# Will this change to a Trainium2 kernel pass its check?

The kernel runs 3 model parts in a row (tinystar, lstm, stablelm) on the 8 cores of one Trainium2 chip. It is written with Tile and Bass and kept as a source tree under src/, which a build step joins into one file. The check builds it, runs it in the instruction-level simulator with the race detector on, and compares the outputs with a reference. The source before the change passes.

## The change

~~~diff
--- a/src/duet.py
+++ b/src/duet.py
@@ -55,22 +55,22 @@
     def pieces(self):
         low, high = (0, 1), (2, 3)
         return (
-            (self.second_drive, self.pump(2), self.drive(1, low), self.turn(3)),
-            (self.drive(1, high), self.own_inputs, self.columns, self.pump(2), self.drive(2, low), self.turn(3)),
-            (self.product(0), self.first_rows, self.pump(2), self.drive(2, high), self.turned_rows(0), self.turn(2)),
-            (self.statistics, self.pump(2), self.drive(3, (0, 1, 2)), self.turn(2)),
-            (self.own_columns, self.pump(2), self.qkv(0), self.drive(3, (3,)), self.turn(2)),
-            (self.pump(2), self.qkv(1), self.product(1), self.rotate, self.turn(2)),
-            (self.queries, self.decode.prepare, self.pump(2), self.scores(0), self.turned_rows(1), self.scores(1), self.rows(0, 1),
+            (self.second_drive, self.pump(3), self.drive(1, low), self.turn(4)),
+            (self.drive(1, high), self.own_inputs, self.columns, self.pump(3), self.drive(2, low), self.turn(2)),
+            (self.product(0), self.first_rows, self.pump(2), self.drive(2, high), self.turned_rows(0), self.turn(4)),
+            (self.statistics, self.pump(3), self.drive(3, (0, 1, 2)), self.turn(2)),
+            (self.own_columns, self.pump(3), self.qkv(0), self.drive(3, (3,))),
+            (self.pump(3), self.qkv(1), self.product(1), self.rotate),
+            (self.queries, self.decode.prepare, self.scores(0), self.pump(3), self.turned_rows(1), self.scores(1), self.rows(0, 1),
              self.weigh(0), self.weigh(1)),
-            (self.pump(2), self.product(2), self.scores(2), self.spread(0), self.spread(1), self.scores(3), self.rows(2, 3), self.mixed(0),
-             self.weigh(2), self.weigh(3), self.mixed(1), self.turned_rows(2)),
+            (self.pump(4), self.scores(2), self.scores(3), self.rows(2, 3), self.spread(0), self.spread(1), self.weigh(2), self.weigh(3),
+             self.qkv(2), self.mixed(0), self.mixed(1), self.spread(2), self.spread(3)),
         )
     def sends(self):
         ls, sl, gather = self.ls, self.sl, self.exchange.gather
         rows = lambda i: lambda: self.outputs.rows(self.exchange, ls, i)
         tokens, store = lambda: self.outputs.tokens(self.exchange, ls), self.outputs
-        return ((), (), (lambda: gather(sl.x[:], ls.first[:]),), (), (rows(0),), (), (rows(1), lambda: store.store_rows(0)), (rows(2), tokens))
+        return ((), (), (lambda: gather(sl.x[:], ls.first[:]),), (), (rows(0),), (), (rows(1), lambda: store.store_rows(0)), (tokens,))
     def run(self, outputs):
         self.outputs = outputs
         lanes, arena, c, ls, sl = self.lanes, self.arena, self.c, self.ls, self.sl
@@ -87,10 +87,11 @@
                 with Section(lanes, "centre") as s:
                     heads.turned(s, arena, c, sl)
         self.mix()
-        outputs.rows(self.exchange, ls, 3)
-        outputs.store_tokens()
         for half in range(2):
             self.exchange.gather(sl.mixall[half][:].rearrange("p r u b -> p r (u b)"), sl.mixt[half][:].rearrange("p u b -> p (u b)"))
+        for i in range(2, 4):
+            outputs.rows(self.exchange, ls, i)
+        outputs.store_tokens()
         for i in range(1, 4):
             outputs.store_rows(i)
         with Section(lanes, "warm") as s:
@@ -105,21 +106,19 @@
     def mix(self):
         d = self.decode
         with Section(self.lanes, "mix") as s:
-            self.stream.pump(s, len(self.stream.loads) - self.stream.sent)
             d.take(s, 0)
             d.take(s, 1)
-            self.product(3)(s)
             d.new_weights(s, 0)
-            d.spread(s, 2)
-            self.qkv(2)(s)
             d.finish(s, 0)
-            d.spread(s, 3)
             d.mix(s, 2)
             d.mix(s, 3)
-            self.turned_rows(3)(s)
+            self.product(2)(s)
             d.new_weights(s, 1)
             d.take(s, 2)
             d.take(s, 3)
             d.finish(s, 1)
+            self.turned_rows(2)(s)
+            self.product(3)(s)
+            self.turned_rows(3)(s)
             s.sp.wait(s.dve, s.dve.n)
 
--- a/src/lstm/cell.py
+++ b/src/lstm/cell.py
@@ -26,7 +26,7 @@
         for k in range(KT):
             last = nc.tensor.matmul(gate(arena, i, t, q), lhsT=p.w_back[:, k, q * P:(q + 1) * P], rhs=state[:, k, :],
                                     start=i + t == 0 and q in (IN, OUT) and k == 0, stop=k == KT - 1, skip_group_check=True)
-            if (q, k) in ((IN, 0), (CELL, KT - 1), (OUT, KT - 1)):
+            if q >= CELL and k == KT - 1:
                 counts.append(s.pe.mark(last))
     s.done(s.pe, p.w_back, arena.pairs[i % 2])
     s.give(p.w_back.name, s.pe)
--- a/src/lstm/steps.py
+++ b/src/lstm/steps.py
@@ -11,20 +11,16 @@
             warm(s, arena, 4, c.ident[:], p.w_back[:, 0, :], 8)
             s.done(s.pe, c.ident)
             cell.drive(s, arena, c, p, 0, (0, 1, 2), (0,))
-            first = most = s.pe.n
+            most = s.pe.n
             cell.drive(s, arena, c, p, 0, (3,), (0,))
             ready = s.pe.n
             s.done(s.pe, state)
         else:
             state = p.state[(n - 1) // 2]
-            first, most, ready = cell.back(s, arena, p, i, t, state[:, (n - 1) % 2])
+            most, ready = cell.back(s, arena, p, i, t, state[:, (n - 1) % 2])
             s.hand(s.pe, state)
         cell.advance(s, arena, p, i, t, most, ready)
-        if n:
-            s.early(s.sp, p.send[1 - t])
-            s.done(s.pe, p.send[1 - t])
-        else:
-            s.sp.wait(s.pe, first)
+        s.sp.wait(s.dve, s.dve.n)
         for piece in pieces:
             piece(s)
     exchange.gather(p.state[i][:, t], p.send[t][:])
--- a/src/schedule.py
+++ b/src/schedule.py
@@ -33,7 +33,7 @@
         for load in loads:
             load.over(slots[slot])
     return [*first, *second[:3], w_back, w_in, h0a, h0b, b_in, w_own, *second[3:], c0, b_row, *keys[:12], *w_q, *w_k, *keys[12:],
-            *values[:10], *w_v, *values[10:], *w_o]
+            *values[:8], *w_v, *values[8:], *w_o]
 def run(tc, ins, outs):
     nc = tc.nc
     arena, lanes = Arena(nc), Lanes(tc, DMAS)
--- a/src/tinystar/layers.py
+++ b/src/tinystar/layers.py
@@ -14,5 +14,5 @@
         if l == 0:
             ffn.run(lanes, arena, c, p, l, stream, exchange, (1, 2, 1))
         else:
-            ffn.run(lanes, arena, c, p, l, stream, exchange, (2, 2, 0), y, tail, lambda s: keys.turn(s, 12))
+            ffn.run(lanes, arena, c, p, l, stream, exchange, (2, 2, 0), y, tail, lambda s: keys.turn(s, 14))
 
~~~

## Review

The change touches duet.py, lstm/cell.py, lstm/steps.py, schedule.py and tinystar/layers.py. How does duet.py order its pieces, pumps, spreads and products before the change?

~~~text
$ cat -n src/duet.py | sed -n '1,80p'
1	from src.common import norm
2	from src.common.order import Section
3	from src.common.types import Act
4	from src.common.warm import warm
5	from src.lstm import cell, project, start, steps
6	from src.stablelm import attend, heads, load, output
7	class Duet:
8	    def __init__(self, lanes, arena, c, ls, sl, keys, stream, exchange, ins, vectors):
9	        self.lanes, self.arena, self.c, self.ls, self.sl, self.stream, self.exchange = lanes, arena, c, ls, sl, stream, exchange
10	        self.keys, self.decode = keys, attend.Decode(lanes.nc, arena, c, sl)
11	        self.own, self.vectors, self.ins = lanes.dma(), vectors, ins
12	    def turn(self, n):
13	        return lambda s: self.keys.turn(s, n)
14	    def pump(self, n):
15	        return lambda s: self.stream.pump(s, n)
16	    def drive(self, i, quarters, step=(0, 1)):
17	        return lambda s: cell.drive(s, self.arena, self.c, self.ls, i, quarters, step)
18	    def second_drive(self, s):
19	        self.drive(0, range(4), (1,))(s)
20	    def columns(self, s):
21	        load.columns(s, self.arena, self.c, self.sl, 4)
22	    def warm(self, n):
23	        def piece(s):
24	            warm(s, self.arena, 5, self.c.ident[:], self.ls.w_back[:, 0, :], n)
25	            s.done(s.pe, self.c.ident)
26	        return piece
27	    def own_inputs(self, s):
28	        project.own_columns(s, self.c, self.ls, s.dve)
29	    def product(self, i):
30	        return lambda s: project.product(s, self.arena, self.c, self.ls, i, 7)
31	    def turned_rows(self, i):
32	        return lambda s: project.turned(s, self.arena, self.c, self.ls, i, 7)
33	    def first_rows(self, s):
34	        project.first_rows(s, self.arena, self.c, self.ls, 6)
35	    def statistics(self, s):
36	        heads.statistics(s, self.sl)
37	    def own_columns(self, s):
38	        load.own_input(s, self.c, self.sl, self.own)
39	    def qkv(self, part):
40	        return lambda s: heads.project(s, self.arena, self.c, self.sl, part)
41	    def rotate(self, s):
42	        heads.rotate(s, self.sl)
43	    def queries(self, s):
44	        heads.spread(s, self.arena, self.c, self.sl, self.decode)
45	    def scores(self, g):
46	        return lambda s: self.decode.scores(s, g)
47	    def rows(self, *groups):
48	        return lambda s: self.decode.rows(s, *groups)
49	    def weigh(self, g):
50	        return lambda s: self.decode.weigh(s, g)
51	    def spread(self, g):
52	        return lambda s: self.decode.spread(s, g)
53	    def mixed(self, g):
54	        return lambda s: self.decode.mix(s, g)
55	    def pieces(self):
56	        low, high = (0, 1), (2, 3)
57	        return (
58	            (self.second_drive, self.pump(2), self.drive(1, low), self.turn(3)),
59	            (self.drive(1, high), self.own_inputs, self.columns, self.pump(2), self.drive(2, low), self.turn(3)),
60	            (self.product(0), self.first_rows, self.pump(2), self.drive(2, high), self.turned_rows(0), self.turn(2)),
61	            (self.statistics, self.pump(2), self.drive(3, (0, 1, 2)), self.turn(2)),
62	            (self.own_columns, self.pump(2), self.qkv(0), self.drive(3, (3,)), self.turn(2)),
63	            (self.pump(2), self.qkv(1), self.product(1), self.rotate, self.turn(2)),
64	            (self.queries, self.decode.prepare, self.pump(2), self.scores(0), self.turned_rows(1), self.scores(1), self.rows(0, 1),
65	             self.weigh(0), self.weigh(1)),
66	            (self.pump(2), self.product(2), self.scores(2), self.spread(0), self.spread(1), self.scores(3), self.rows(2, 3), self.mixed(0),
67	             self.weigh(2), self.weigh(3), self.mixed(1), self.turned_rows(2)),
68	        )
69	    def sends(self):
70	        ls, sl, gather = self.ls, self.sl, self.exchange.gather
71	        rows = lambda i: lambda: self.outputs.rows(self.exchange, ls, i)
72	        tokens, store = lambda: self.outputs.tokens(self.exchange, ls), self.outputs
73	        return ((), (), (lambda: gather(sl.x[:], ls.first[:]),), (), (rows(0),), (), (rows(1), lambda: store.store_rows(0)), (rows(2), tokens))
74	    def run(self, outputs):
75	        self.outputs = outputs
76	        lanes, arena, c, ls, sl = self.lanes, self.arena, self.c, self.ls, self.sl
77	        start.send_inputs(ls, self.exchange)
78	        with Section(lanes, "start_state") as s:
79	            start.start_state(s, arena, c, ls)
80	            c.table(s, Act.Exp)
~~~

The rest of duet.py, up to line 124, holds run and mix. In what order do mix, product(3), the rows and the mixt gathers stand in the old source?

~~~text
$ cat -n src/duet.py | sed -n '80,124p'
80	            c.table(s, Act.Exp)
81	            load.small(s, self.ins, sl, self.vectors)
82	            self.keys.turn(s, 6)
83	        for n, (pieces, sends) in enumerate(zip(self.pieces(), self.sends())):
84	            steps.run(lanes, arena, c, ls, n, self.exchange, pieces, sends)
85	            if n == 3:
86	                norm.power(lanes, c, sl, self.exchange.cc.last_trigger)
87	                with Section(lanes, "centre") as s:
88	                    heads.turned(s, arena, c, sl)
89	        self.mix()
90	        outputs.rows(self.exchange, ls, 3)
91	        outputs.store_tokens()
92	        for half in range(2):
93	            self.exchange.gather(sl.mixall[half][:].rearrange("p r u b -> p r (u b)"), sl.mixt[half][:].rearrange("p u b -> p (u b)"))
94	        for i in range(1, 4):
95	            outputs.store_rows(i)
96	        with Section(lanes, "warm") as s:
97	            warm(s, arena, 0, self.c.ident[:], sl.w[2][:, 0:2, :], 5)
98	            s.done(s.pe, sl.w[2], self.c.ident)
99	        for half in range(2):
100	            output.run(lanes, arena, sl, half)
101	            rows = slice(half * 64, half * 64 + 64)
102	            self.exchange.to_first(sl.y2all[half][rows], sl.y2[half][rows], lambda r: sl.y2all[half][rows, r, :])
103	        for half in range(2):
104	            outputs.store_last(sl.y2all[half], half)
105	    def mix(self):
106	        d = self.decode
107	        with Section(self.lanes, "mix") as s:
108	            self.stream.pump(s, len(self.stream.loads) - self.stream.sent)
109	            d.take(s, 0)
110	            d.take(s, 1)
111	            self.product(3)(s)
112	            d.new_weights(s, 0)
113	            d.spread(s, 2)
114	            self.qkv(2)(s)
115	            d.finish(s, 0)
116	            d.spread(s, 3)
117	            d.mix(s, 2)
118	            d.mix(s, 3)
119	            self.turned_rows(3)(s)
120	            d.new_weights(s, 1)
121	            d.take(s, 2)
122	            d.take(s, 3)
123	            d.finish(s, 1)
124	            s.sp.wait(s.dve, s.dve.n)
~~~

duet.py imports Section from common/order.py, the likely home of its marks. What do done, early, hand, give, claim and sp.wait do to the counts?

~~~text
$ cat -n src/common/order.py | sed -n '1,76p'
1	class Lane:
2	    def __init__(self, engine, sem):
3	        self.engine, self.sem, self.n, self.seen = engine, sem, 0, {}
4	    def mark(self, inst, by=1):
5	        inst.then_inc(self.sem, by)
6	        self.n += by
7	        return self.n
8	    def wait(self, other, n):
9	        if n > self.seen.get(other, 0):
10	            self.engine.wait_ge(other.sem, n)
11	            self.seen[other] = n
12	    def wait_self(self):
13	        self.wait(self, self.n)
14	class Lanes:
15	    def __init__(self, tc, dmas):
16	        nc = tc.nc
17	        self.tc, self.nc = tc, nc
18	        self.spare = [tc.alloc_semaphore(f"dma{i}") for i in range(dmas)]
19	        self.pe = Lane(nc.tensor, tc.alloc_semaphore("lane_pe"))
20	        self.act = Lane(nc.scalar, tc.alloc_semaphore("lane_act"))
21	        self.dve = Lane(nc.vector, tc.alloc_semaphore("lane_dve"))
22	        self.pool = Lane(nc.gpsimd, tc.alloc_semaphore("lane_pool"))
23	        self.sp = Lane(nc.sync, None)
24	        self.dmas = []
25	    def dma(self):
26	        lane = Lane(None, self.spare.pop(0))
27	        self.dmas.append(lane)
28	        return lane
29	class Section:
30	    def __init__(self, lanes, name):
31	        self.lanes, self.name, self.keys, self.credits, self.arrivals = lanes, name, {}, {}, {}
32	        self.ends, self.hands, self.banks = {}, [], {}
33	        self.pe, self.act, self.dve, self.pool, self.sp = lanes.pe, lanes.act, lanes.dve, lanes.pool, lanes.sp
34	    def _all(self):
35	        return [self.pe, self.act, self.dve, self.pool, self.sp, *self.lanes.dmas]
36	    def __enter__(self):
37	        for lane in self._all():
38	            lane.n, lane.seen = 0, {}
39	        self.guard = self.lanes.tc.tile_critical(name=self.name, done=self.keys)
40	        self.guard.__enter__()
41	        return self
42	    def done(self, lane, *tensors):
43	        self.banks.update({(lane, t.name): (lane.n, t) for t in tensors if t.name.startswith("banks")})
44	        self.ends.setdefault(lane, {}).update((t.name, t) for t in tensors if not t.name.startswith("banks"))
45	    def hand(self, lane, *tensors, skip=0):
46	        self.hands.append((lane, lane.n + skip, tensors))
47	    def alone(self, c, lane, *tensors):
48	        self.hand(lane, *tensors)
49	        lane.mark(lane.engine.copy(c.spark[:], c.minus_half[:]) if lane is self.act else lane.engine.engine_nop())
50	    def early(self, lane, *tensors):
51	        lane.engine.clobber_nop([lane.engine.lower_ap(t[:]) for t in tensors])
52	    def give(self, what, lane, n=None):
53	        self.credits.setdefault(what, []).append((lane, lane.n if n is None else n))
54	    def claim(self, lane, *what):
55	        for one in what:
56	            for other, n in self.credits.pop(one, ()):
57	                lane.wait(other, n)
58	    def arrived(self, lane, tensor):
59	        for dma, n in self.arrivals.get(tensor.name, ()):
60	            lane.wait(dma, n)
61	    def load(self, lane, out, in_, *tensors, engine=None, run=None):
62	        cap = {"max_dma_last_dim": run} if run else {}
63	        n = lane.mark((engine or self.lanes.nc.sync).dma_start(out=out, in_=in_, **cap), 16)
64	        if tensors:
65	            self.done(lane, *tensors)
66	        return n
67	    def __exit__(self, *args):
68	        if args[0] is None:
69	            for (lane, _), (n, bank) in self.banks.items():
70	                self.keys.setdefault((lane.sem, n), []).append(bank[:])
71	            for lane, n, tensors in self.hands:
72	                self.keys.setdefault((lane.sem, min(n, lane.n)), []).extend(t[:] for t in tensors)
73	            for lane in self._all():
74	                if lane.n:
75	                    self.keys.setdefault((lane.sem, lane.n), []).extend(t[:] for t in self.ends.get(lane, {}).values())
76	        return self.guard.__exit__(*args)
~~~

In duet.py mix starts with a pump of all remaining loads (line 108), which the change deletes; order.py shows done keyed on lane counts, hand fixing the count at its call (plus skip, at most the final count), and early placing a clobber_nop. The schedule builds the list of loads that the pumps send, with the values split at 10 moved to 8. Which loads does schedule.py list, and from which plans do their tiles come?

~~~text
$ cat -n src/schedule.py | sed -n '1,52p'
1	from src.common.arena import Arena
2	from src.common.consts import Consts
3	from src.common.exchange import Exchange
4	from src.common.order import Lanes
5	from src.common.stream import RING, Stream, split
6	from src.duet import Duet
7	from src.outputs import Outputs
8	from src.lstm import load as lstm_load
9	from src.lstm import start as lstm_start
10	from src.lstm.config import STEPS
11	from src.lstm.plan import Plan as LstmPlan
12	from src.stablelm import load as stablelm_load
13	from src.stablelm.keys import Keys
14	from src.stablelm.plan import Plan as StablelmPlan
15	from src.tinystar import layers as tinystar
16	from src.tinystar import load as tinystar_load
17	from src.tinystar.plan import Plan as TinystarPlan
18	SENDS = 2 + 2 * 2 + 2 + STEPS + 1 + 1 + STEPS // 2 + 2 + 2
19	DMAS = RING + 4
20	def all_loads(ins, c, ts, ls, sl):
21	    first, second = tinystar_load.loads(ins, ts, 0), tinystar_load.loads(ins, ts, 1)
22	    keys = stablelm_load.cache(sl.raw, ins["stablelm_k_past"], lambda out, src: split(out, src, 4))
23	    values = stablelm_load.cache(sl.values, ins["stablelm_v_past"], lambda out, src: split(out, src, 4))
24	    w_q, w_k, w_v, w_o = stablelm_load.weights(ins, sl)
25	    slots = ts.slots.tensors
26	    for i, load in enumerate(values[12:]):
27	        load.over(sl.keys[i])
28	    for i, slot in ((0, 5), (2, 2), (4, 3), (6, 4)):
29	        for load in values[i:i + 2]:
30	            load.over(slots[slot])
31	    w_back, w_in, h0a, h0b, c0, b_row, b_in, w_own = lstm_load.loads(ins, c, ls)
32	    for slot, loads in ((0, w_q), (1, w_k), (6, (c0, *w_v))):
33	        for load in loads:
34	            load.over(slots[slot])
35	    return [*first, *second[:3], w_back, w_in, h0a, h0b, b_in, w_own, *second[3:], c0, b_row, *keys[:12], *w_q, *w_k, *keys[12:],
36	            *values[:10], *w_v, *values[10:], *w_o]
37	def run(tc, ins, outs):
38	    nc = tc.nc
39	    arena, lanes = Arena(nc), Lanes(tc, DMAS)
40	    ts, ls, sl = TinystarPlan(arena), LstmPlan(arena), StablelmPlan(arena)
41	    stream = Stream(lanes)
42	    def first(s, c):
43	        tinystar_load.first(s, ins, c, ts, lanes.dma())
44	    c = Consts(lanes, arena, first)
45	    outputs = Outputs(nc, outs, c.pid)
46	    stream.add(all_loads(ins, c, ts, ls, sl))
47	    keys, vectors = Keys(sl), lanes.dma()
48	    buffers = [*(t[:] for t in (*ts.kvall, *ts.htx, ts.partx, *ls.xt, *ls.state, sl.x, *sl.mixall, *sl.y2all)), *outputs.buffers()]
49	    with Exchange(tc, SENDS, buffers) as exchange:
50	        hand_over = lambda s, ready: lstm_start.turned(s, arena, c, ls, ready)
51	        tinystar.run(lanes, arena, c, ts, stream, exchange, ins, vectors, (ls.b_in, sl.bias), ls.y0, hand_over, keys)
52	        Duet(lanes, arena, c, ls, sl, keys, stream, exchange, ins, vectors).run(outputs)
~~~

The change moves spread(2) and spread(3) from mix into step 7 and reorders scores and mixed within their sections, all in stablelm/attend.py by way of Decode. Which waits guard take, new_weights, finish and mix, in lines 79 to 143?

~~~text
$ cat -n src/stablelm/attend.py | sed -n '79,143p'
79	        s.act.wait(s.dve, s.dve.n)
80	        self.follow(s, s.act, "cleared")
81	        for h in range(HEADS):
82	            rows = slice(h * PER, (h + 1) * PER)
83	            moves.copy(s, s.dve if h < 2 else s.act, out[rows, h], src[rows])
84	        for lane in (s.act, s.dve):
85	            self.note(s, lane, "spread", g)
86	            s.done(lane, p.stat, p.weights, p.back, p.px[g])
87	    def mix(self, s, g):
88	        nc, p, bank = self.nc, self.p, MIX[g]
89	        s.claim(s.pe, bank)
90	        self.follow(s, s.pe, "spread", g)
91	        ps = self.arena.bank(bank)[:, 0:8 * PER]
92	        for b in range(g * PER, (g + 1) * PER):
93	            values, at = p.values[b // CHUNK], b % PER * 8
94	            s.arrived(s.pe, values)
95	            for pair in range(2):
96	                last = nc.tensor.matmul(ps[:, at:at + 8], lhsT=values[:, b % CHUNK, pair * P:(pair + 1) * P], rhs=p.px[g][:, pair, :, b % PER],
97	                                        start=at == 0 and pair == 0, stop=b % PER == PER - 1 and pair == 1, skip_group_check=True)
98	        s.pe.mark(last)
99	        self.note(s, s.pe, "mixed", g)
100	        s.done(s.pe, p.px[g], self.arena.pairs[bank // 2], *p.values[PARTS * g:PARTS * (g + 1)])
101	    def take(self, s, g):
102	        p, pair = self.p, self.arena.pairs[MIX[g] // 2]
103	        src = self.arena.bank(MIX[g])[:, 0:8 * PER].rearrange("p (b h s) -> p s h b", h=HEADS, s=2)
104	        for t, lane in enumerate((s.act, s.dve)):
105	            rows = slice(t * E, (t + 1) * E)
106	            self.follow(s, lane, "mixed", g)
107	            moves.copy(s, lane, p.m1[rows, :, g * PER:(g + 1) * PER], src[rows, t])
108	            self.note(s, lane, "taken", g)
109	            s.give(MIX[g], lane)
110	            s.done(lane, p.m1, pair)
111	    def new_weights(self, s, half):
112	        rows = slice(half * 64, half * 64 + 64)
113	        for g in (2 * half, 2 * half + 1):
114	            self.follow(s, s.dve, "spread", g)
115	        s.dve.wait_self()
116	        s.claim(s.pe, 6)
117	        s.give(6, s.dve, regroup(s, self.p, self.arena.bank(6), self.p.stat[:, 5, :], self.p.stat[:, 6, :], half, rows))
118	    def finish(self, s, half):
119	        nc, p = self.nc, self.p
120	        rows = slice(half * 64, half * 64 + 64)
121	        for g in (2 * half, 2 * half + 1):
122	            self.follow(s, s.pe, "taken", g)
123	        s.claim(s.pe, 2 + half)
124	        ps = self.arena.bank(2 + half)[rows, 0:OWN]
125	        for h in range(HEADS):
126	            last = nc.tensor.matmul(ps[:, h * E:(h + 1) * E], lhsT=p.m1[:, h, rows], rhs=p.stack[:], start=h == 0, stop=h == 3, skip_group_check=True)
127	        n = s.pe.mark(last)
128	        heads = lambda t: t.rearrange("p (h e) -> p h e", e=E)
129	        new = heads(p.qkv[rows, 2 * OWN:])
130	        s.claim(s.dve, "qkv")
131	        s.dve.wait_self()
132	        s.dve.mark(nc.vector.tensor_tensor(heads(p.mix32[rows, :]), new, p.stat[rows, 6, :].unsqueeze(2).to_broadcast([64, HEADS, E]), Alu.mult))
133	        s.dve.wait_self()
134	        s.dve.wait(s.pe, n)
135	        n = s.dve.mark(nc.vector.tensor_tensor(p.mixb[rows, :], p.mix32[rows, :], ps, Alu.add))
136	        s.claim(s.pe, 7)
137	        s.pe.wait(s.dve, n)
138	        out = self.arena.bank16(7)[:, 0:P]
139	        n = moves.turn(s, self.c, out, [p.mixb[rows, u * P:(u + 1) * P] for u in range(2)], rows)
140	        s.give(7, s.dve, moves.copy_after(s, s.dve, p.mixt[half][:].rearrange("p u b -> p (u b)"), out, (s.pe, n)))
141	        s.done(s.pe, p.m1, p.stack, p.mixb, self.c.ident, self.arena.pairs[1], self.arena.pairs[3])
142	        s.hand(s.dve, p.mixt[half])
143	        s.done(s.dve, p.mix32, p.mixb, p.stat, p.qkv, self.arena.pairs[1], self.arena.pairs[3])
~~~

finish writes mixb and mixt. Where does stablelm/plan.py, which schedule.py imports, place m1, mix32, mixb and mixt?

~~~text
$ cat -n src/stablelm/plan.py | sed -n '1,55p'
1	from src.common.types import BF16, F32, P
2	from src.stablelm.config import BATCH, CHUNK, GROUPS, HALF, HEADS, KT, OWN, PER, ROT, RUN
3	KB = 1024
4	VALUES = (("ring", 45 * KB), ("ring", 18 * KB), ("ring", 27 * KB), ("ring", 36 * KB), ("raw", 0), ("ring", 0), ("keys", 0), ("keys", 8 * KB))
5	class Plan:
6	    def __init__(self, arena):
7	        const = arena.region("const", skip=14 * KB + 512)
8	        self.rows = const.take("sl_rows", [2 * KT, P], BF16)
9	        self.vec = const.take("sl_vec", [P, 2 * KT], F32)
10	        self.bias = const.take("sl_bias", [P, 3 * OWN], BF16)
11	        self.cs16 = const.take("sl_cs16", [P, 4, ROT], BF16)
12	        self.cs = const.take("sl_cs", [P, 4, ROT], F32)
13	        self.stack = const.take("sl_stack", [P, OWN // HEADS], BF16)
14	        self.place = const.take("sl_place", [P, PER], F32)
15	        self.quarter = const.take("sl_quarter", [P, GROUPS], F32)
16	        self.w = [arena.region("ring", skip=skip * KB).take(f"sl_w{n}", [P, KT, OWN], BF16) for n, skip in (("q", 0), ("k", 9), ("v", 54))]
17	        self.w_o = arena.region("ring", skip=9 * KB).take("sl_w_o", [P, KT, OWN], BF16)
18	        keys = arena.region("keys")
19	        self.keys = [keys.take(f"sl_k{i}", [P, CHUNK, P, 2], BF16) for i in range(BATCH // CHUNK)]
20	        keys = arena.region("keys", skip=P)
21	        self.raw = [keys.take(f"sl_raw{i}", [P, CHUNK, RUN], BF16) for i in range(BATCH // CHUNK)]
22	        places = [(name, skip + at) for name, skip in VALUES for at in (0, 4 * KB)]
23	        self.values = [arena.region(name, skip=skip).take(f"sl_v{i}", [P, CHUNK, RUN], BF16) for i, (name, skip) in enumerate(places)]
24	        early = arena.region("act")
25	        self.x = early.take("sl_x", [P, 8, P], BF16)
26	        self.xown = early.take("sl_xown", [P, OWN], BF16)
27	        self.st = early.take("sl_st", [P, 2, 6], F32)
28	        self.mv = early.take("sl_mv", [P, 2], F32)
29	        self.rstd = early.take("sl_rstd", [P, 1], F32)
30	        self.stat = early.take("sl_stat", [P, 8, GROUPS], F32)
31	        self.ht = arena.region("act", skip=26112).take("sl_ht", [P, KT, P], BF16)
32	        early = arena.region("act", skip=26112 + 4 * KB)
33	        self.qkv = early.take("sl_qkv", [P, 3 * OWN], F32)
34	        self.rot = early.take("sl_rot", [P, 2, 8 * 2 * ROT], F32)
35	        self.qd = early.take("sl_qd", [P, OWN], BF16)
36	        self.qx = early.take("sl_qx", [P, 2, HEADS, BATCH], BF16)
37	        assert early.at <= arena.region("act", skip=36 * KB).at
38	        late = arena.region("act", skip=8 * KB)
39	        self.y2all = [late.take(f"sl_y2all{i}", [P, 8, OWN], BF16) for i in range(2)]
40	        self.xn = arena.region("act", skip=43904).take("sl_xn", [P, HALF], BF16)
41	        dead = arena.region("const", skip=2 * KB)
42	        self.scores = dead.take("sl_scores", [P, GROUPS, P], F32)
43	        self.back = dead.take("sl_back", [P, GROUPS, P], BF16)
44	        self.weights = dead.take("sl_weights", [P, GROUPS, P], BF16)
45	        self.px = [dead.take(f"sl_px{g}", [P, 2, 8, PER], BF16) for g in range(GROUPS)]
46	        self.conv = dead.take("sl_conv", [P, 2, P], F32)
47	        assert dead.at <= arena.region("const", skip=11 * KB).at
48	        late = arena.region("act", skip=16 * KB)
49	        self.m1 = late.take("sl_m1", [P, HEADS, P], BF16)
50	        self.mix32 = late.take("sl_mix32", [P, OWN], F32)
51	        self.mixb = late.take("sl_mixb", [P, OWN], BF16)
52	        self.mixt = [late.take(f"sl_mixt{i}", [P, 2, P // 2], BF16) for i in range(2)]
53	        self.y2 = [late.take(f"sl_y2{i}", [P, OWN], BF16) for i in range(2)]
54	        late = arena.region("act", skip=3 * KB)
55	        self.mixall = [late.take(f"sl_mixall{i}", [P, 8, 2, P // 2], BF16) for i in range(2)]
~~~

product(2), product(3) and their turned rows now stand after finish(0) in the mix section and use lstm/project.py. Which banks and claims do product and turned use?

~~~text
$ cat -n src/lstm/project.py | sed -n '1,41p'
1	import concourse.bass as bass
2	from src.common import moves
3	from src.common.types import P, Alu
4	from src.lstm.config import AHEAD, FT, KT, PER, SEQS
5	def own_columns(s, c, p, lane):
6	    for i, n in enumerate(AHEAD):
7	        src = p.xt[i][:].rearrange("p r (n f b) -> p n f r b", f=FT, b=PER)[:, :, bass.ds(c.pid % FT, 1)]
8	        out = p.xown[:, i:i + n, :].rearrange("p n (f r b) -> p n f r b", f=1, r=8)
9	        lane.mark((s.lanes.nc.scalar.copy if lane is s.act else s.lanes.nc.vector.tensor_copy)(out, src))
10	    s.done(lane, p.xown, *p.xt)
11	def product(s, arena, c, p, i, bank):
12	    nc = s.lanes.nc
13	    ps = arena.bank(bank)[:, 0:2 * SEQS]
14	    s.claim(s.pe, bank)
15	    for k in range(KT):
16	        last = nc.tensor.matmul(ps, lhsT=p.w_own[:, k, :], rhs=p.state[i][:, :, k, :], start=k == 0, stop=k == KT - 1)
17	    s.dve.wait(s.pe, s.pe.mark(last))
18	    by_core = lambda t: t.rearrange("p (r b) -> p r b", r=8)
19	    for t in range(2):
20	        out, x = p.yt[:, t, :].rearrange("p (b r) -> p r b", r=8), by_core(p.xown[:, 2 * i + t, :])
21	        last = nc.vector.scalar_tensor_tensor(out, by_core(ps[:, t * SEQS:(t + 1) * SEQS]), p.b_own[:, 0:1], x, Alu.add, Alu.add)
22	    n = s.dve.mark(last)
23	    s.give(bank, s.dve)
24	    s.give("yt", s.dve, n)
25	    s.done(s.pe, p.w_own, p.state[i], arena.pairs[bank // 2])
26	    s.done(s.dve, p.yt, p.b_own, p.xown, arena.pairs[bank // 2])
27	def turned(s, arena, c, p, i, bank):
28	    ps = arena.bank16(bank)[0:SEQS, 0:2 * P]
29	    s.claim(s.pe, bank, "yt")
30	    n = moves.turn(s, c, ps, [p.yt[:, t, :] for t in range(2)])
31	    s.give(bank, s.act, moves.copy_after(s, s.act, p.y1[i][:].rearrange("p t u -> p (t u)"), ps, (s.pe, n)))
32	    s.done(s.pe, p.yt, c.ident, arena.pairs[bank // 2])
33	    s.hand(s.act, p.y1[i])
34	    s.done(s.act, arena.pairs[bank // 2])
35	def first_rows(s, arena, c, p, bank):
36	    ps = arena.bank16(bank)[:, 0:P]
37	    s.claim(s.pe, bank, "yt")
38	    n = moves.turn(s, c, ps, [p.yt[:].rearrange("p t b -> p (t b)")[:, 0:P]])
39	    s.give(bank, s.dve, moves.copy_after(s, s.dve, p.first[:], ps, (s.pe, n)))
40	    s.done(s.pe, p.yt)
41	    s.hand(s.dve, p.first)
~~~

The hazards are the reuse of yt and bank 7, and shared bytes; product reads p.state, and state and send lie in lstm/plan.py. Where does lstm/plan.py place state, yt, y1 and send?

~~~text
$ cat -n src/lstm/plan.py | sed -n '1,36p'
1	from src.common.types import BF16, F32, P
2	from src.lstm.config import AHEAD, FT, HID, KT, PER, SEQS, STEPS
3	class Plan:
4	    def inputs(self, n, k):
5	        src = self.xt[0] if n == 0 else self.xt[1]
6	        return src[:].rearrange("p r (n f b) -> p n f r b", f=FT, b=PER)[:, max(n - 1, 0), k]
7	    def __init__(self, arena):
8	        early = arena.region("act", skip=3072)
9	        self.xt = [early.take(f"ls_xt{i}", [P, 8, n * FT * PER], BF16) for i, n in enumerate(AHEAD)]
10	        act = arena.region("act", skip=12 * 1024)
11	        self.state = [act.take(f"ls_state{i}", [P, 2, KT, SEQS], BF16) for i in range(4)]
12	        h0t = act.at
13	        self.h0t = act.take("ls_h0t", [P, KT, SEQS], BF16)
14	        self.xown = arena.place("ls_xown", [P, STEPS, SEQS], BF16, h0t)
15	        act = arena.region("act", skip=36 * 1024)
16	        self.send = [act.take(f"ls_send{i}", [P, SEQS], BF16) for i in range(2)]
17	        self.cell = [act.take(f"ls_cell{i}", [P, SEQS], F32) for i in range(2)]
18	        self.gate = act.take("ls_gate", [P, 4, SEQS], F32)
19	        self.prod = act.take("ls_prod", [P, 2, SEQS], F32)
20	        self.xsend = act.take("ls_xsend", [P, STEPS, FT, PER], BF16)
21	        self.yt = act.take("ls_yt", [P, 2, SEQS], BF16)
22	        self.y1 = [act.take(f"ls_y1{i}", [SEQS, 2, P], BF16) for i in range(4)]
23	        self.y0 = arena.region("act", skip=46080).take("y0", [P, FT * P], BF16)
24	        const = arena.region("const", skip=11 * 1024)
25	        self.w_own = const.take("ls_w_own", [P, KT, P], BF16)
26	        self.b_in = const.take("ls_b_in", [P, 4 * P], BF16)
27	        self.b_own = const.take("ls_b_own", [P, 1], F32)
28	        raw = arena.region("raw")
29	        self.w_in = raw.take("ls_w_in", [P, KT, 4 * P], BF16)
30	        self.w_back = raw.take("ls_w_back", [P, KT, 4 * P], BF16)
31	        keys = arena.region("keys", skip=60 * 1024 + P)
32	        self.h0 = [keys.take(f"ls_h0{i}", [SEQS, HID // 2], BF16) for i in range(2)]
33	        late = arena.region("ring", skip=62 * 1024)
34	        self.c0 = late.take("ls_c0", [SEQS, P], BF16)
35	        self.b_row = late.take("ls_b_row", [1, P], BF16)
36	        self.first = late.take("ls_first", [P, P], BF16)
~~~

stablelm/plan.py lines 48-53 start m1, mix32, mixb, mixt at act 16 KB; ls_state starts at 12 KB. Which SEQS, KT and HID in lstm/config.py size ls_state?

~~~text
$ cat -n src/lstm/config.py | sed -n '1,6p'
1	STEPS, SEQS, HID = 8, 96, 1024
2	KT = HID // 128
3	FT = 6
4	FIRST_I, PER = 32, 12
5	IN, FORGET, CELL, OUT = range(4)
6	AHEAD = (1, STEPS - 1)
~~~

The m1, mix32 and mixb tiles start at act 16 KB and take bytes by HEADS and OWN, whose values no line has shown. What do the constants in stablelm/config.py hold?

~~~text
$ grep -rnE = src/stablelm/config.py
1:BATCH, D, HEADS, E, PAST = 128, 2048, 4, 64, 128
2:HALF = D // 2
3:KT = D // 128
4:OWN = HEADS * E
5:RUN = 4 * E
6:GROUPS, PER = 4, 32
7:CHUNK = 8
8:PARTS = PER // CHUNK
9:ROT = 8
10:EPS = 1e-6
11:SCALE = 0.125
~~~

SEQS 96 and KT 8 make ls_state 2*8*96*2=3072 bytes, so ls_state2 spans act 18 to 21 KB; m1 1 KB and mix32 1 KB from 16 KB put mixb at 18 KB and mixt at 18.5 KB, inside it. What do docs say of critical sections over overlapping tensors?

~~~text
$ grep -rnE 'tile_critical|overlap(s|ping)? (tensor|memory|bytes)|alloc_sbuf_tensor_at|NaN-fill|now another|not the tensor|poison|dead tensor|last writer|uninitiali[sz]ed' docs
(library or docs, not printed)
~~~

The docs grep pointed to docs/trainium-docs/programming-models/02-tile.md lines 118 to 160 on alias tensors at critical edges, and says Tile adds no waits between a body's own instructions. Do those lines refuse a body where ls_state2 is read after mixb and mixt write its bytes?

~~~text
$ cat -n docs/trainium-docs/programming-models/02-tile.md | sed -n '116,166p'
(library or docs, not printed)
~~~

Lines 118 to 164 of 02-tile.md showed no refusal of aliases used inside one body: with done=, tensors that alloc_sbuf_tensor_at put on shared bytes under different names are kept in order by Tile in ordinary code and where a section begins and ends, while the order among a body's own instructions stays the kernel's. So product(2) would execute and read bytes of mixb and mixt. Does the check stop at product(2) in the mix section, which reads ls_state2 after finish(0) wrote mixb and mixt[0] there?

## Verdict

1. The change moves product(2) from step 7 into mix, after finish(0).
2. yt and bank 7: product claims bank 7 and gives bank 7 and yt; turned claims both and gives bank 7 (lstm/project.py 14-31). This hazard is closed.
3. Memory: ls_state starts at act 12 KB, each 2*8*96*2=3072 bytes, so ls_state2 is 18 to 21 KB. From 16 KB, m1 takes 1 KB and mix32 1 KB; mixb takes 18 to 18.5 KB and mixt[0] the next 256 bytes.
4. Before, product(2) read ls_state2 in step 7, and Tile ordered aliases at the section's edge. Now finish(0) writes mixb and mixt[0] first; bank 7's claim orders product(2) after the mixt copy, so this is no race but a certain read of another tensor's bytes.
5. Tile adds no waits between the instructions of a body, and the lines read name no refusal of such a read, so the build likely passes. Bad read weighs most; wrong values would be the milder report.

Forecast: bad read.

## The check

~~~text
tile_stack_tinystar_lstm_stablelm.py: 35 modules, 1683 lines
E   concourse.bass_interp.WorkerFailure: Worker process crashed during simulation: 1 (exit code 1), 2 (exit code 1), 3 (exit code 1), 4 (exit code 1), 5 (exit code 1), 6 (exit code 1), 7 (exit code 1), 8 (exit code 1)
E   Worker 1 raised RuntimeError: Attempt to read data for sbuf tensor timed_kernel/ls_state2_147 (id: 60) accessed memory that's potentially conflicting with
E     - timed_kernel/sl_mixb_258 (debug: Some(OpDebugInfo(OpDebugInfoData { op_name: None, tensorizer_id: None, filename: Some("tile_stack_tinystar_lstm_stablelm.py"), lineno: Some(40), bass_funcname: Some("common_arena__Arena.place"), kernel_name: Some("test_tile_stack_tinystar_lstm_stablelm:timed_kernel"), 
E    [len(self.mem_ids) = 185]
E   caused by RuntimeError: in instruction I-4909: OpDebugInfo(OpDebugInfoData { op_name: None, tensorizer_id: None, filename: Some("tile_stack_tinystar_lstm_stablelm.py"), lineno: Some(385), bass_funcname: Some("lstm_project__product"), kernel_name: Some("test_tile_stack_tinystar_lstm_stablelm:timed_kernel"), 
E   (The other workers' errors are in this exception's `raised`, and on stderr.)
1 failed
~~~

## Finding the cause

By the message, product reads ls_state2 where sl_mixb last wrote, in lstm_project product. A cure should run product(2) ahead of finish(0). Does outputs.py read y1 rows or tokens in an order that the changed sends break?

~~~text
$ cat -n src/outputs.py | sed -n '1,25p'
1	from src.common.types import BF16, P
2	from src.lstm.config import SEQS, STEPS
3	from src.tinystar.config import D
4	class Outputs:
5	    def __init__(self, nc, outs, pid):
6	        self.nc, self.outs, self.pid = nc, outs, pid
7	        self.y0 = nc.dram_tensor("y0all", [P, 8, D], BF16)
8	        self.y1 = [nc.dram_tensor(f"y1all{i}", [SEQS, 8, 2 * P], BF16) for i in range(STEPS // 2)]
9	    def buffers(self):
10	        return [self.y0[:, :, :], *(t[:, :, :] for t in self.y1)]
11	    def tokens(self, exchange, ls):
12	        exchange.to_first(self.y0[:, :, :], ls.y0[:], lambda r: self.y0[:, r, :])
13	    def rows(self, exchange, ls, i):
14	        exchange.to_first(self.y1[i][:, :, :], ls.y1[i][:].rearrange("b t u -> b (t u)"), lambda r: self.y1[i][:, r, :])
15	    def store_tokens(self):
16	        self.nc.sync.dma_start(out=self.outs[0].rearrange("(i c) d -> i c d", c=8), in_=self.y0[:, :, :], max_dma_last_dim=512,
17	                               cond=self.pid < 1)
18	    def store_rows(self, i):
19	        for k in range(2):
20	            first = (2 * i + k) * SEQS
21	            rows = self.outs[1][first:first + SEQS, :].rearrange("b (r u) -> b r u", u=P)
22	            self.nc.sync.dma_start(out=rows, in_=self.y1[i][:, :, k * P:(k + 1) * P], cond=self.pid < 1)
23	    def store_last(self, y2, half):
24	        rows = slice(half * 64, half * 64 + 64)
25	        self.nc.sync.dma_start(out=self.outs[2][rows, :], in_=y2[rows].rearrange("b r n -> b (r n)"), cond=self.pid < 1)
~~~

How do lines 84 to 124 of src/duet.py read now, and which line follows take of group 1?

~~~text
$ cat -n src/duet.py | sed -n '84,124p'
84	            steps.run(lanes, arena, c, ls, n, self.exchange, pieces, sends)
85	            if n == 3:
86	                norm.power(lanes, c, sl, self.exchange.cc.last_trigger)
87	                with Section(lanes, "centre") as s:
88	                    heads.turned(s, arena, c, sl)
89	        self.mix()
90	        for half in range(2):
91	            self.exchange.gather(sl.mixall[half][:].rearrange("p r u b -> p r (u b)"), sl.mixt[half][:].rearrange("p u b -> p (u b)"))
92	        for i in range(2, 4):
93	            outputs.rows(self.exchange, ls, i)
94	        outputs.store_tokens()
95	        for i in range(1, 4):
96	            outputs.store_rows(i)
97	        with Section(lanes, "warm") as s:
98	            warm(s, arena, 0, self.c.ident[:], sl.w[2][:, 0:2, :], 5)
99	            s.done(s.pe, sl.w[2], self.c.ident)
100	        for half in range(2):
101	            output.run(lanes, arena, sl, half)
102	            rows = slice(half * 64, half * 64 + 64)
103	            self.exchange.to_first(sl.y2all[half][rows], sl.y2[half][rows], lambda r: sl.y2all[half][rows, r, :])
104	        for half in range(2):
105	            outputs.store_last(sl.y2all[half], half)
106	    def mix(self):
107	        d = self.decode
108	        with Section(self.lanes, "mix") as s:
109	            d.take(s, 0)
110	            d.take(s, 1)
111	            d.new_weights(s, 0)
112	            d.finish(s, 0)
113	            d.mix(s, 2)
114	            d.mix(s, 3)
115	            self.product(2)(s)
116	            d.new_weights(s, 1)
117	            d.take(s, 2)
118	            d.take(s, 3)
119	            d.finish(s, 1)
120	            self.turned_rows(2)(s)
121	            self.product(3)(s)
122	            self.turned_rows(3)(s)
123	            s.sp.wait(s.dve, s.dve.n)
~~~

finish and turned_rows both use moves for bank 7 and the transposes. Which marks do turn, copy and copy_after in common/moves.py set?

~~~text
$ cat -n src/common/moves.py | sed -n '1,15p'
1	from src.common.types import P
2	def turn(s, c, out, tiles, rows=slice(0, P)):
3	    n, at = rows.stop - rows.start, 0
4	    for t in tiles:
5	        cols = t.shape[-1]
6	        last = s.lanes.nc.tensor.transpose(out[0:cols, at:at + n], t, c.ident[rows, rows])
7	        at += n
8	    return s.pe.mark(last)
9	def copy(s, lane, out, in_):
10	    nc = s.lanes.nc
11	    return lane.mark((nc.scalar.copy if lane is s.act else nc.vector.tensor_copy)(out, in_))
12	def copy_after(s, lane, out, in_, *counts):
13	    for other, n in counts:
14	        lane.wait(other, n)
15	    return copy(s, lane, out, in_)
~~~

The lines after 166 of 02-tile.md list what is left to the kernel in a done section.

~~~text
$ cat -n docs/trainium-docs/programming-models/02-tile.md | sed -n '166,190p'
(library or docs, not printed)
~~~

outputs.py lines 11 to 22 gave no order that the changed sends break: rows read y1 and tokens read y0. duet.py lines 109 to 116 put product(2) behind finish(0). moves.py shows one mark per turn and copy. Does the kernel pass with product(2) between take(1) and new_weights(0), with the changed pumps and turns kept?

The message names a read of ls_state2 over bytes that sl_mixb last wrote, in lstm project.product. lstm/plan.py line 11 places each state in 2*8*96*2=3072 bytes from act 12 KB, so ls_state2 spans 18 to 21 KB. stablelm/plan.py lines 48 to 52 start at 16 KB: m1 takes 1 KB, mix32 1 KB, so mixb starts at 18 KB and mixt[0] at 18.5 KB, both inside ls_state2. The change moved product(2) from step 7 into mix at duet.py line 115, behind finish(0) at line 112, which writes mixb (attend.py 135) and mixt[0] (attend.py 140). product(2) then multiplies those bytes as LSTM state (lstm/project.py 16). Both accesses stand in the body of one done= section, where the order among the body's own instructions is the kernel's.

~~~diff
--- a/src/duet.py
+++ b/src/duet.py
@@ -108,11 +108,11 @@
         with Section(self.lanes, "mix") as s:
             d.take(s, 0)
             d.take(s, 1)
+            self.product(2)(s)
             d.new_weights(s, 0)
             d.finish(s, 0)
             d.mix(s, 2)
             d.mix(s, 3)
-            self.product(2)(s)
             d.new_weights(s, 1)
             d.take(s, 2)
             d.take(s, 3)
~~~

The check likely passes. product(2) reads ls_state2 on PE before finish(0); DVE waits for product's PE mark before its own yt write, and the mixb and mixt writes come later on DVE, so the read is ordered ahead of them. m1 and mix32 lie below 18 KB.

~~~text
tile_stack_tinystar_lstm_stablelm.py: 35 modules, 1683 lines
Relative error of output 0 in the simulator: 4.565e-03
Relative error of output 1 in the simulator: 4.891e-03
Relative error of output 2 in the simulator: 5.973e-03
1 passed
~~~

The fix was run again with one part left out at a time (lines of the changed kernel):
- src/duet.py:111: needed; without it: E   AssertionError: relative error 5.685956e-01 > 2e-2 in output 1
- src/duet.py:115: needed; without it: E   concourse.bass_interp.WorkerFailure: Worker process crashed during simulation: 1 (exit code 1), 2 (exit code 1), 3 (exit code 1), 4 (exit code 1), 5 (exit code 1), 6 (exit code 1), 7 (exit code 1)

## Why

The change moved product(2) from step 7 into the mix section of src/duet.py, behind finish(0). src/lstm/plan.py places ls_state2 at 18 to 21 KB of the act region; src/stablelm/plan.py places mixb from 18 KB and mixt[0] from 18.5 KB, inside it. finish(0) writes into both tiles, and product(2) then reads ls_state2 on PE. The failing run names ls_state2_147 as potentially conflicting with sl_mixb_258, in lstm_project__product. Moving product(2) between take(1) and new_weights(0), with the rest of the change kept, passed. The printed message names mixb; the runs do not isolate mixt[0].

In these runs product(2) failed after finish(0) had written over part of ls_state2, and held when it read ls_state2 first, in step 7 before the change or in mix ahead of finish(0) after the fix.

Read before the verdict: src/duet.py:1-80, src/duet.py:80-124, src/common/order.py:1-76, src/schedule.py:1-52, src/stablelm/attend.py:79-143, src/stablelm/plan.py:1-55, src/lstm/project.py:1-41, src/lstm/plan.py:1-36, src/lstm/config.py:1-6, docs/trainium-docs/programming-models/02-tile.md:116-166.
